# Will this change to a Trainium2 kernel pass its check?

The kernel runs 3 model parts in a row (gptneo, yuan, nllbd) on the 8 cores of one Trainium2 chip. It is written with Tile and Bass and kept as a source tree under src/, which a build step joins into one file. The check builds it, runs it in the instruction-level simulator with the race detector on, and compares the outputs with a reference. The source before the change passes.

## The change

~~~diff
--- a/src/nllbd/config.py
+++ b/src/nllbd/config.py
@@ -9,5 +9,6 @@
 QKV_BANKS = (4, 5, 6)
 SELF_BANK, SELF_TURN, SELF_MIX = 7, 2, 3
 CQ_BANK, CROSS_BANKS, CROSS_TURN, CROSS_MIX = 6, (4, 5), (2, 3), 7
+WARM_BANK = 7
 UP_BANKS, DOWN_BANKS, SUM_BANK = (4, 5), (6, 7), 4
 
--- a/src/nllbd/cross.py
+++ b/src/nllbd/cross.py
@@ -1,4 +1,4 @@
-from src.common import soft
+from src.common import soft, warm
 from src.nllbd import mixing
 from src.nllbd.config import CQ_BANK, CROSS_BANKS, CROSS_MIX, CROSS_TURN, MEM_TILES, TILES
 from src.nllbd.self_in import query
@@ -13,6 +13,7 @@
     pe.wait(q)
     s = [k.bank(b)[:, 0:384] for b in CROSS_BANKS]
     ready = [pe.mark(nc.tensor.matmul(out=s[i], lhsT=k.sb("n_q")[:], rhs=k.sb("n_ck")[:, i, :], start=True, stop=True)) for i in range(2)]
+    warm.run(k, CQ_BANK, 10)
     e, p, cv = k.sb("n_e"), k.sb("n_p"), k.sb("n_cv")
     ready = soft.rows(k, s, [e[:, i, :] for i in range(2)], [p[:, i, :] for i in range(2)], k.sb("n_stat")[:, 24:28], ready)
     groups = [([p[:, i, a * 128:a * 128 + 128] for a in range(MEM_TILES)], [cv[:, a, i, :] for a in range(MEM_TILES)]) for i in range(2)]
--- a/src/nllbd/loads.py
+++ b/src/nllbd/loads.py
@@ -10,15 +10,14 @@
 def _whole(k, name, v, n):
     w = k.ins["nllbd_" + v].rearrange("(k p) n -> p k n", p=128)
     return [k.stream.load(name, w[:, t, :], lambda x: x[:, t, :]) for t in range(n)]
-def memory(k, after):
+def first(k, after):
     k.sp.wait(*after)
     _whole(k, "n_mem", "mem", MEM_TILES)
+    _tiled(k, ("ck", "cv", "q", "k", "v"))
+    _line(k, "n_bo", "o")
 def self_weights(k, after):
-    qkv = _tiled(k, ("q", "k", "v"), after)
-    line = _line(k, "n_bo", "o")
-    _tiled(k, ("ck", "cv"))
+    k.sp.wait(*after)
     _whole(k, "n_wo", "w_o", TILES)
-    return qkv, line
 def cross_weights(k, after):
     q, = _tiled(k, ("cq",), after)
     line = _line(k, "n_bco", "co")
--- a/src/nllbd/residual.py
+++ b/src/nllbd/residual.py
@@ -10,7 +10,7 @@
         more = k.sb("y1")[:, 2 * c:2 * c + 2, :].rearrange("p r f -> p (r f)")
         points.append(k.pe.mark(k.nc.tensor.matmul(out=out, lhsT=k.sb("ident")[:], rhs=more, start=False, stop=False, skip_group_check=True)))
     return points
-def add_bias(k, line, landed):
+def add_bias(k, line, landed=None):
     k.pe.wait(landed)
     for c, out in enumerate(banks(k)):
         k.nc.tensor.matmul(out=out, lhsT=k.sb("ones")[:], rhs=k.sb(line)[:, c * 512:c * 512 + 512], start=False, stop=False, skip_group_check=True)
--- a/src/nllbd/rows.py
+++ b/src/nllbd/rows.py
@@ -1,14 +1,16 @@
-from src.common import norm, turn
+from src.common import norm, turn, warm
 from src.common.consts import EPS
 from src.common.vectors import gain
-from src.nllbd.config import TILES, TURN_BANKS
+from src.nllbd.config import TILES, TURN_BANKS, WARM_BANK
 def normed(k, pieces, which, ready):
     xn, h, stat = k.sb("n_xn"), k.sb("n_h"), k.sb("n_stat")
     p = norm.moments(k, pieces, stat, ready)
     halves = norm.centred_halves(k, [xn[:, 0:512], xn[:, 512:1024]], pieces, stat, p, EPS["nllbd"])
+    warm.run(k, WARM_BANK, 16)
     k.pe.wait(*halves)
     low = turn.blocks(k, TURN_BANKS[0], [xn[:, t::TILES] for t in range(4)])
     high = turn.blocks(k, TURN_BANKS[1], [xn[:, t::TILES] for t in range(4, 8)])
+    warm.run(k, WARM_BANK, 5)
     g, b = gain(k, "nllbd_g_" + which), gain(k, "nllbd_b_" + which)
     return turn.scaled_dve(k, TURN_BANKS[0], h, g[:, 0:4], b[:, 0:4], low) + turn.scaled_act(k, TURN_BANKS[1], h[:, 4:8, :], g[:, 4:8], b[:, 4:8], high)
 
--- a/src/nllbd/self_in.py
+++ b/src/nllbd/self_in.py
@@ -4,13 +4,12 @@
 def query(k, source, name, ready):
     k.dve.wait(ready)
     return k.dve.mark(k.nc.vector.tensor_scalar(out=k.sb("n_q")[:], in0=source, scalar1=bias(k, name), scalar2=SCALE, op0=OP.add, op1=OP.mult))
-def run(k, tiles, landed):
+def run(k, tiles):
     nc, pe, act, h = k.nc, k.pe, k.act, k.sb("n_h")
     banks = [k.bank(b)[:, 0:128] for b in QKV_BANKS]
     done = []
     for i, n in enumerate("qkv"):
         w = k.sb("n_w" + n)
-        pe.wait(landed[i])
         for t in range(TILES):
             pe.wait(tiles[t])
             a, b = (h, w) if n == "v" else (w, h)
--- a/src/nllbd/self_mix.py
+++ b/src/nllbd/self_mix.py
@@ -1,6 +1,6 @@
-from src.common import soft
+from src.common import soft, warm
 from src.nllbd import mixing
-from src.nllbd.config import SELF_BANK, SELF_MIX, SELF_TURN
+from src.nllbd.config import QKV_BANKS, SELF_BANK, SELF_MIX, SELF_TURN
 def mask(k):
     k.nc.tensor.matmul(out=k.bank(SELF_BANK)[:, 0:256], lhsT=k.sb("ident")[:], rhs=k.sb("mask")[:], start=True, stop=False)
 def run(k, q, kp, vp):
@@ -8,6 +8,7 @@
     k.pe.wait(q, kp)
     m = k.nc.tensor.matmul(out=s, lhsT=k.sb("n_q")[:], rhs=k.sb("n_kp")[:].rearrange("p h r -> p (h r)"), start=False, stop=True)
     point = k.pe.mark(m)
+    warm.run(k, QKV_BANKS[0], 10)
     pr = [p[:, i, 0:128] for i in range(2)]
     ready = soft.rows(k, [s[:, i * 128:i * 128 + 128] for i in range(2)], [e[:, i, 0:128] for i in range(2)], pr, k.sb("n_stat")[:, 24:28], [point],
                       s.rearrange("p (h r) -> p h r", h=2))
--- a/src/schedule.py
+++ b/src/schedule.py
@@ -1,8 +1,9 @@
-from src.common import consts, vectors
+from src.common import consts, vectors, warm
 from src.common.exchange import Exchange
 from src.common.kernel import Kernel
 from src.gptneo import down, loads as g_loads, norm as g_norm, plan as g_plan, reduce, up
 from src.gptneo.config import TURN_BANKS
+from src.nllbd.config import CQ_BANK, MEM_BANKS, UP_BANKS
 from src.nllbd import cross, finish, loads as n_loads, memory, mlp, plan as n_plan, residual, rows, self_in, self_mix
 from src.yuan import keys, loads as y_loads, norm as y_norm, out, plan as y_plan, project, rope, scores, soften, values
 from src.yuan.config import AHEAD, CHUNKS
@@ -26,7 +27,6 @@
         ident = consts.make(k)
         late = vectors.load_late(k)
         k.table("exp")
-        y_loads.out_weights(k)
         spread = vectors.spread_early(k, small, ident, TURN_BANKS[1])
         h = g_norm.run(k, landed, spread, ident)
         k.table("gelu")
@@ -57,8 +57,9 @@
             scored = scores.chunk(k, c, turned[c][0], qt)
             if c % 4 == 3:
                 kept += scores.keep(k, c // 4, scored, cleared)
+        y_loads.out_weights(k)
         landed = [y_loads.cache(k, "v", c, (turned[c][1],)) for c in range(CHUNKS)]
-        n_loads.memory(k, (projected,))
+        n_loads.first(k, (projected, scored))
         normed, diag = soften.rows(k, kept, new)
         weights = soften.columns(k, normed, cleared)
         values.begin(k, v, diag)
@@ -66,29 +67,28 @@
             mixed = values.chunk(k, c, landed[c], weights)
         values.finish(k, 0, mixed)
     x.gather(k.arena.peek("mix")[:, :, 0, :], k.arena.peek("y_mt")[:, 0, :])
-    with k.stage("yuan_mid"):
-        for c in (4, 5):
-            values.chunk(k, c, landed[c], weights)
-        out.run(k, 0)
-    x.gather(k.arena.peek("y1")[0:64], k.arena.peek("y_ys0")[:])
     with k.stage("yuan_late"):
-        for c in (6, 7):
+        for c in range(4, CHUNKS):
             mixed = values.chunk(k, c, landed[c], weights)
         values.finish(k, 1, mixed)
     x.gather(k.arena.peek("mix")[:, :, 1, :], k.arena.peek("y_mt")[:, 1, :])
+    with k.stage("yuan_out_early"):
+        out.run(k, 0)
+    x.gather(k.arena.peek("y1")[0:64], k.arena.peek("y_ys0")[:])
     with k.stage("yuan_out"):
         memory.turned(k)
         residual.begin(k)
         out.run(k, 1)
+        warm.run(k, MEM_BANKS[0], 16)
     x.gather(k.arena.peek("y1")[64:128], k.arena.peek("y_ys1")[:])
     with k.stage("nllbd_self"):
         ready = residual.add_first(k)
-        qkv, line = n_loads.self_weights(k, ready[:1])
+        n_loads.self_weights(k, ready[:1])
         finish.yuan(k)
         tiles = rows.normed(k, residual.banks(k), "a", ready)
         self_mix.mask(k)
-        self_mix.run(k, *self_in.run(k, tiles, qkv))
-        residual.add_bias(k, "n_bo", line)
+        self_mix.run(k, *self_in.run(k, tiles))
+        residual.add_bias(k, "n_bo")
     x.gather(k.arena.peek("mixa")[:], k.arena.peek("n_mt")[:])
     with k.stage("nllbd_memory"):
         memory.projected(k)
@@ -98,6 +98,7 @@
         tiles = rows.normed(k, residual.banks(k), "c", ready)
         cross.run(k, tiles, q)
         residual.add_bias(k, "n_bco", line)
+        warm.run(k, CQ_BANK, 16)
     nc.sync.dma_start(out=outs[0][:, :], in_=k.arena.peek("y0")[:])
     x.gather(k.arena.peek("mixc")[:], k.arena.peek("n_mt")[:])
     with k.stage("nllbd_mlp"):
@@ -105,6 +106,7 @@
         w_up, w_down = n_loads.mlp_weights(k, (come,))
         tiles = rows.normed(k, residual.banks(k), "m", ready)
         mlp.down(k, mlp.up(k, tiles, w_up), w_down)
+        warm.run(k, UP_BANKS[0], 16)
     nc.sync.dma_start(out=outs[1][:, :], in_=k.arena.peek("n_y1")[:])
     x.swap(k.arena.peek("parts1")[:], k.arena.peek("n_part")[:])
     with k.stage("nllbd_sum"):
--- a/src/yuan/config.py
+++ b/src/yuan/config.py
@@ -1,7 +1,7 @@
 TILES = 16
 CHUNKS = 8
 PAIRS = 8
-AHEAD = 5
+AHEAD = 3
 SCALE = 0.088388348
 KEY_BANKS = (0, 1, 2, 3)
 TURN_BANKS = (6, 7)
--- a/src/yuan/loads.py
+++ b/src/yuan/loads.py
@@ -5,7 +5,7 @@
     return [k.stream.load("y_w" + n, k.ins["yuan_w_" + n].rearrange("(p k) n -> p k n", k=TILES), run=512) for n in "qkv"]
 def out_weights(k):
     w = k.ins["yuan_w_o"].rearrange("(k e) n -> e k n", e=128)
-    return k.stream.group("heads", k.nc.gpsimd, [("y_wo", lambda t, j=j: t[:, j, :], w[:, j, :]) for j in range(TILES)])
+    return [k.stream.load("y_wo", w[:, j, :], lambda t: t[:, j, :]) for j in range(TILES)]
 def cache(k, which, c, after):
     source = k.ins[f"yuan_{which}_past"].rearrange("(c n b) h (s r) e -> c (b h s) n (r e)", c=CHUNKS, n=PAIRS, r=4)
     return k.stream.load(f"y_kv{c}", source[c], after=after)
~~~

## Review

The diff imports warm from src.common and calls warm.run with bank numbers such as WARM_BANK, CQ_BANK, MEM_BANKS[0] and UP_BANKS[0]. This grep asks where warm and the bank constants are defined and used in src/nllbd, so that the banks that the new matmuls write can be compared with the banks of live tiles.

~~~text
$ grep -rnE 'warm|_BANKS?\b|_TURN\b|_MIX\b|def bank' src/nllbd
src/nllbd/self_in.py:3:from src.nllbd.config import QKV_BANKS, SCALE, TILES
src/nllbd/self_in.py:9:    banks = [k.bank(b)[:, 0:128] for b in QKV_BANKS]
src/nllbd/self_mix.py:3:from src.nllbd.config import SELF_BANK, SELF_MIX, SELF_TURN
src/nllbd/self_mix.py:5:    k.nc.tensor.matmul(out=k.bank(SELF_BANK)[:, 0:256], lhsT=k.sb("ident")[:], rhs=k.sb("mask")[:], start=True, stop=False)
src/nllbd/self_mix.py:7:    s, e, p = k.bank(SELF_BANK)[:, 0:256], k.sb("n_e"), k.sb("n_p")
src/nllbd/self_mix.py:15:    return mixing.run(k, [(pr, values)], ready, [vp], (SELF_TURN,), SELF_MIX, "nllbd_b_v")
src/nllbd/cross.py:3:from src.nllbd.config import CQ_BANK, CROSS_BANKS, CROSS_MIX, CROSS_TURN, MEM_TILES, TILES
src/nllbd/cross.py:7:    out = k.bank(CQ_BANK)[:, 0:128]
src/nllbd/cross.py:14:    s = [k.bank(b)[:, 0:384] for b in CROSS_BANKS]
src/nllbd/cross.py:19:    return mixing.run(k, groups, ready, [], CROSS_TURN, CROSS_MIX, "nllbd_b_cv")
src/nllbd/config.py:5:ROW_BANKS = (0, 1)
src/nllbd/config.py:6:TURN_BANKS = (2, 3)
src/nllbd/config.py:7:MEM_BANKS = (4, 5, 6)
src/nllbd/config.py:8:CK_BANK, CV_BANK = 7, 4
src/nllbd/config.py:9:QKV_BANKS = (4, 5, 6)
src/nllbd/config.py:10:SELF_BANK, SELF_TURN, SELF_MIX = 7, 2, 3
src/nllbd/config.py:11:CQ_BANK, CROSS_BANKS, CROSS_TURN, CROSS_MIX = 6, (4, 5), (2, 3), 7
src/nllbd/config.py:12:UP_BANKS, DOWN_BANKS, SUM_BANK = (4, 5), (6, 7), 4
src/nllbd/mlp.py:4:from src.nllbd.config import DOWN_BANKS, HIDDEN, TILES, UP_BANKS
src/nllbd/mlp.py:10:        out = k.bank(UP_BANKS[m // 2])[:, m % 2 * 128:m % 2 * 128 + 128]
src/nllbd/mlp.py:17:                source, bj = k.bank(UP_BANKS[m // 2])[:, j % 2 * 128:j % 2 * 128 + 128], b[:, j:j + 1]
src/nllbd/mlp.py:27:    for c, bank in enumerate(DOWN_BANKS):
src/nllbd/rows.py:4:from src.nllbd.config import TILES, TURN_BANKS
src/nllbd/rows.py:10:    low = turn.blocks(k, TURN_BANKS[0], [xn[:, t::TILES] for t in range(4)])
src/nllbd/rows.py:11:    high = turn.blocks(k, TURN_BANKS[1], [xn[:, t::TILES] for t in range(4, 8)])
src/nllbd/rows.py:13:    return turn.scaled_dve(k, TURN_BANKS[0], h, g[:, 0:4], b[:, 0:4], low) + turn.scaled_act(k, TURN_BANKS[1], h[:, 4:8, :], g[:, 4:8], b[:, 4:8], high)
src/nllbd/memory.py:4:from src.nllbd.config import CK_BANK, CV_BANK, MEM_BANKS, MEM_TILES, TILES
src/nllbd/memory.py:8:        p = turn.blocks(k, MEM_BANKS[a], [mem[:, a, t::TILES] for t in range(TILES)])
src/nllbd/memory.py:10:        points.append(evac.copy(k, lane, memt[:, :, a * 128:a * 128 + 128], k.half(MEM_BANKS[a]).rearrange("p (t r) -> p t r", t=TILES), p))
src/nllbd/memory.py:18:    out = k.bank(CK_BANK)[:, 0:384]
src/nllbd/memory.py:27:    out = k.bank(CV_BANK)[:, 0:384].rearrange("p (a f) -> p a f", a=MEM_TILES)
src/nllbd/finish.py:3:from src.nllbd.config import SUM_BANK
src/nllbd/finish.py:9:    total = k.bank(SUM_BANK)[:, 0:128]
src/nllbd/residual.py:1:from src.nllbd.config import ROW_BANKS, TILES
src/nllbd/residual.py:2:def banks(k):
src/nllbd/residual.py:3:    return [k.bank(b) for b in ROW_BANKS]
~~~

The grep covered src/nllbd and gave the banks: MEM_BANKS is (4, 5, 6), CK_BANK is 7, CV_BANK is 4, QKV_BANKS is (4, 5, 6); it did not show warm. In memory.py lines 8-10 MEM_BANKS[a] is filled by turn.blocks and read by evac.copy, and the diff warms MEM_BANKS[0] after memory.turned. Which engines and waits surround those accesses in memory.py?

~~~text
$ cat -n src/nllbd/memory.py | sed -n '1,40p'
1	from src.common import evac, turn
2	from src.common.vectors import bias
3	from src.common.kinds import FN, OP
4	from src.nllbd.config import CK_BANK, CV_BANK, MEM_BANKS, MEM_TILES, TILES
5	def turned(k):
6	    mem, memt, points = k.sb("n_mem"), k.sb("n_memt"), []
7	    for a in range(MEM_TILES):
8	        p = turn.blocks(k, MEM_BANKS[a], [mem[:, a, t::TILES] for t in range(TILES)])
9	        lane = k.act if a == 1 else k.dve
10	        points.append(evac.copy(k, lane, memt[:, :, a * 128:a * 128 + 128], k.half(MEM_BANKS[a]).rearrange("p (t r) -> p t r", t=TILES), p))
11	    return points
12	def clear(k):
13	    for n in ("n_ck", "n_cv", "n_kp", "n_vp"):
14	        p = k.pool.mark(k.nc.gpsimd.memset(k.sb(n)[:], 0.0))
15	    return p
16	def projected(k):
17	    nc, memt = k.nc, k.sb("n_memt")
18	    out = k.bank(CK_BANK)[:, 0:384]
19	    for t in range(TILES):
20	        m = nc.tensor.matmul(out=out, lhsT=k.sb("n_wck")[:, t, :], rhs=memt[:, t, :], start=t == 0, stop=t == TILES - 1)
21	    p = k.pe.mark(m)
22	    ck, b = k.sb("n_ck"), bias(k, "nllbd_b_ck")
23	    k.dve.wait(p)
24	    k.dve.mark(nc.vector.tensor_scalar(out=ck[0:64, 0, :], in0=out[0:64], scalar1=b[0:64], scalar2=None, op0=OP.add))
25	    k.act.wait(p)
26	    k.act.mark(nc.scalar.activation(out=ck[64:128, 1, :], in_=out[64:128], func=FN.Identity, bias=b[64:128], scale=1.0))
27	    out = k.bank(CV_BANK)[:, 0:384].rearrange("p (a f) -> p a f", a=MEM_TILES)
28	    for a in range(MEM_TILES):
29	        for t in range(TILES):
30	            m = nc.tensor.matmul(out=out[:, a, :], lhsT=memt[:, t, a * 128:a * 128 + 128], rhs=k.sb("n_wcv")[:, t, :],
31	                                 start=a == t == 0, stop=t == TILES - 1, skip_group_check=True)
32	    k.dve.wait(k.pe.mark(m))
33	    for i in range(2):
34	        own = slice(i * 64, i * 64 + 64)
35	        k.dve.mark(nc.vector.tensor_copy(out=k.sb("n_cv")[:, :, i, own], in_=out[:, :, own]))
~~~

The lines show that memory.turned returns the points of its three copies, on DVE for a = 0 and 2 and on ACT for a = 1, while the diff calls it without using them, and that projected reads n_wck and n_wcv with no explicit wait in lines 16-35. The diff puts warm.run on MEM_BANKS[0] after out.run. What does src/common/warm.py write, and does it wait for anything?

~~~text
$ cat -n src/common/warm.py | sed -n '1,40p'
1	def run(k, bank, n):
2	    for _ in range(n):
3	        m = k.nc.tensor.matmul(out=k.bank(bank)[:, 0:256], lhsT=k.sb("ident")[:], rhs=k.sb("mask")[:], start=True, stop=True, skip_group_check=True)
4	    k.pe.mark(m)
~~~

warm.run makes no explicit wait: lines 1-4 write columns 0 to 255 of a bank from ident and mask with start=True, then mark PE. Open hazards are overwrites of banks still being read and loads now without a wait. From k.bank, k.sb, k.stage and mark: how does src/common/kernel.py create dependencies and stages?

~~~text
$ cat -n src/common/kernel.py | sed -n '1,80p'
1	from contextlib import contextmanager
2	from src.common.arena import Arena
3	from src.common.banks import Banks
4	from src.common.lane import Lane
5	from src.common.stream import Stream
6	class Kernel:
7	    def __init__(self, tc, ins, outs, stack):
8	        nc = tc.nc
9	        self.tc, self.nc, self.ins, self.outs = tc, nc, ins, outs
10	        self.arena, self.banks = Arena(nc, stack), Banks(nc)
11	        self.sb, self.bank, self.half = self.arena.__getitem__, self.banks.floats, self.banks.halves
12	        self.pe, self.act = Lane(tc, "pe", nc.tensor), Lane(tc, "act", nc.scalar)
13	        self.dve, self.pool = Lane(tc, "dve", nc.vector), Lane(tc, "pool", nc.gpsimd)
14	        self.sp = Lane(tc, "sp", nc.sync)
15	        self.lanes = [self.pe, self.act, self.dve, self.pool, self.sp]
16	        self.section, self.done = 0, None
17	        self.stream = Stream(self)
18	        self.tables = {"exp": "natural_log_exp_and_others", "gelu": "gelu_apprx_tanh_and_others"}
19	    def lists(self, point, *tensors):
20	        self.done.setdefault((point.sem, point.value), []).extend(t[:] for t in tensors)
21	    def ends(self, point, *names):
22	        self.named.update(names)
23	        self.lists(point, *(self.arena.peek(n) for n in names))
24	    def table(self, which):
25	        self.nc.scalar.preload_act_table_set(self.tables[which])
26	    @contextmanager
27	    def stage(self, name):
28	        self.section += 1
29	        self.done, self.named = {}, set()
30	        for lane in self.lanes:
31	            lane.restart(self.section)
32	        self.stream.restart()
33	        self.arena.used.clear()
34	        self.banks.used.clear()
35	        with self.tc.tile_critical(name=name, done=self.done):
36	            yield
37	            last = [(lane.sem, lane.count) for lane in self.lanes if lane.count]
38	            used = [self.arena.peek(n) for n in sorted(self.arena.used - self.named)] + [self.banks.banks[i] for i in sorted(self.banks.used)]
39	            for key in last:
40	                self.done.setdefault(key, []).extend(t[:] for t in used)
~~~

kernel.py lines 26-40 open each stage as a tile_critical section, with lanes restarted and the tiles and banks used attached to final lane counts; inside a stage only explicit waits were seen. A warm.run on a bank that another engine reads earlier in the same stage therefore calls for an order of PE behind that reader. Which accesses and stage boundaries stand between memory.projected, the normed rows and the other warmed banks in src/schedule.py?

~~~text
$ cat -n src/schedule.py | sed -n '48,122p'
48	        qt, new = rope.run(k, qk)
49	        k.pool.wait(projected)
50	        k.pool.mark(nc.gpsimd.memset(k.sb("y_spad")[:], 0.0))
51	        cleared = k.pool.mark(nc.gpsimd.memset(k.sb("y_blk")[:], 0.0))
52	        memory.clear(k)
53	        kept = []
54	        for c in range(CHUNKS):
55	            if c + AHEAD < CHUNKS:
56	                turned.append(keys.turn_chunk(k, c + AHEAD, landed[c + AHEAD], free))
57	            scored = scores.chunk(k, c, turned[c][0], qt)
58	            if c % 4 == 3:
59	                kept += scores.keep(k, c // 4, scored, cleared)
60	        landed = [y_loads.cache(k, "v", c, (turned[c][1],)) for c in range(CHUNKS)]
61	        n_loads.memory(k, (projected,))
62	        normed, diag = soften.rows(k, kept, new)
63	        weights = soften.columns(k, normed, cleared)
64	        values.begin(k, v, diag)
65	        for c in range(4):
66	            mixed = values.chunk(k, c, landed[c], weights)
67	        values.finish(k, 0, mixed)
68	    x.gather(k.arena.peek("mix")[:, :, 0, :], k.arena.peek("y_mt")[:, 0, :])
69	    with k.stage("yuan_mid"):
70	        for c in (4, 5):
71	            values.chunk(k, c, landed[c], weights)
72	        out.run(k, 0)
73	    x.gather(k.arena.peek("y1")[0:64], k.arena.peek("y_ys0")[:])
74	    with k.stage("yuan_late"):
75	        for c in (6, 7):
76	            mixed = values.chunk(k, c, landed[c], weights)
77	        values.finish(k, 1, mixed)
78	    x.gather(k.arena.peek("mix")[:, :, 1, :], k.arena.peek("y_mt")[:, 1, :])
79	    with k.stage("yuan_out"):
80	        memory.turned(k)
81	        residual.begin(k)
82	        out.run(k, 1)
83	    x.gather(k.arena.peek("y1")[64:128], k.arena.peek("y_ys1")[:])
84	    with k.stage("nllbd_self"):
85	        ready = residual.add_first(k)
86	        qkv, line = n_loads.self_weights(k, ready[:1])
87	        finish.yuan(k)
88	        tiles = rows.normed(k, residual.banks(k), "a", ready)
89	        self_mix.mask(k)
90	        self_mix.run(k, *self_in.run(k, tiles, qkv))
91	        residual.add_bias(k, "n_bo", line)
92	    x.gather(k.arena.peek("mixa")[:], k.arena.peek("n_mt")[:])
93	    with k.stage("nllbd_memory"):
94	        memory.projected(k)
95	    with k.stage("nllbd_cross"):
96	        come, ready = residual.add_projected(k, "mixa", "n_wo")
97	        q, line = n_loads.cross_weights(k, (come,))
98	        tiles = rows.normed(k, residual.banks(k), "c", ready)
99	        cross.run(k, tiles, q)
100	        residual.add_bias(k, "n_bco", line)
101	    nc.sync.dma_start(out=outs[0][:, :], in_=k.arena.peek("y0")[:])
102	    x.gather(k.arena.peek("mixc")[:], k.arena.peek("n_mt")[:])
103	    with k.stage("nllbd_mlp"):
104	        come, ready = residual.add_projected(k, "mixc", "n_wco")
105	        w_up, w_down = n_loads.mlp_weights(k, (come,))
106	        tiles = rows.normed(k, residual.banks(k), "m", ready)
107	        mlp.down(k, mlp.up(k, tiles, w_up), w_down)
108	    nc.sync.dma_start(out=outs[1][:, :], in_=k.arena.peek("n_y1")[:])
109	    x.swap(k.arena.peek("parts1")[:], k.arena.peek("n_part")[:])
110	    with k.stage("nllbd_sum"):
111	        finish.add_up(k)
112	    x.gather(k.arena.peek("y2")[:], k.arena.peek("n_ys")[:])
113	    with k.stage("nllbd_out"):
114	        finish.out(k)
115	    nc.sync.dma_start(out=outs[2][:, :], in_=k.arena.peek("n_out")[:])
~~~

schedule.py lines 93-95 give memory.projected its own stage, apart from rows.normed, while lines 79-82 put memory.turned, residual.begin and out.run in one stage whose returned points are dropped. MEM_BANKS[0] is bank 4, read by a DVE copy in memory.py line 10. From out.run: does src/yuan/out.py make PE wait on that copy before warm.run overwrites bank 4?

~~~text
$ cat -n src/yuan/out.py | sed -n '1,40p'
1	from src.common import evac
2	from src.yuan.config import OUT_BANKS
3	def run(k, half):
4	    nc, mix, wo, out = k.nc, k.sb("mix"), k.sb("y_wo"), k.bank(OUT_BANKS[half])[0:64, 0:256]
5	    for j in range(16):
6	        m = nc.tensor.matmul(out=out, lhsT=mix[:, j // 2, half, j % 2 * 64:j % 2 * 64 + 64], rhs=wo[:, j, :], start=j == 0, stop=j == 15)
7	    evac.copy(k, k.dve, k.sb(f"y_ys{half}")[:], out, k.pe.mark(m))
~~~

out.py lines 3-7 run 16 matmuls into OUT_BANKS[half] and let only DVE copy after the PE mark; no PE wait on an earlier DVE copy stands there. The remaining step on PE between memory.turned and warm.run in that stage is residual.begin. Does src/nllbd/residual.py make PE wait on DVE, and does add_bias with landed=None reach a wait?

~~~text
$ cat -n src/nllbd/residual.py | sed -n '1,40p'
1	from src.nllbd.config import ROW_BANKS, TILES
2	def banks(k):
3	    return [k.bank(b) for b in ROW_BANKS]
4	def begin(k):
5	    for c, out in enumerate(banks(k)):
6	        k.nc.tensor.matmul(out=out, lhsT=k.sb("ident")[:], rhs=k.sb("y0")[:, c * 512:c * 512 + 512], start=True, stop=False, skip_group_check=True)
7	def add_first(k):
8	    points = []
9	    for c, out in enumerate(banks(k)):
10	        more = k.sb("y1")[:, 2 * c:2 * c + 2, :].rearrange("p r f -> p (r f)")
11	        points.append(k.pe.mark(k.nc.tensor.matmul(out=out, lhsT=k.sb("ident")[:], rhs=more, start=False, stop=False, skip_group_check=True)))
12	    return points
13	def add_bias(k, line, landed):
14	    k.pe.wait(landed)
15	    for c, out in enumerate(banks(k)):
16	        k.nc.tensor.matmul(out=out, lhsT=k.sb("ones")[:], rhs=k.sb(line)[:, c * 512:c * 512 + 512], start=False, stop=False, skip_group_check=True)
17	def add_projected(k, box, weights):
18	    mix, w, points = k.sb(box), k.sb(weights), []
19	    for c, out in enumerate(banks(k)):
20	        for t in range(TILES):
21	            if c == 0 and t == 1:
22	                come = k.pe.mark(m)
23	            m = k.nc.tensor.matmul(out=out, lhsT=mix[:, t, :], rhs=w[:, t, c * 512:c * 512 + 512], start=False, stop=t == TILES - 1, skip_group_check=True)
24	        points.append(k.pe.mark(m))
25	    return come, points
~~~

residual.begin, lines 4-6, makes no wait, so nothing read so far lets PE wait on the bank 4 copy; add_bias calls k.pe.wait(landed), which would pass None. Left to settle are turn.blocks, evac.copy, Lane.wait and the stream's waits. Where over src/common are waits, marks and restarts defined, and does turn.blocks contain a wait?

~~~text
$ grep -rnE 'wait|def (blocks|copy|mark|wait|restart|load|group)|is None|is not None' src/common
src/common/soft.py:5:    dve.wait(ready[0])
src/common/soft.py:6:    if shared is not None:
src/common/soft.py:9:        dve.wait(ready[i])
src/common/soft.py:12:        act.wait(tops[i])
src/common/soft.py:15:        dve.wait(p)
src/common/soft.py:16:        dve.wait(dve.mark(nc.vector.reciprocal(out=total, in_=total)))
src/common/turn.py:2:def blocks(k, bank, sources):
src/common/turn.py:9:    dve.wait(ready)
src/common/turn.py:10:    shift = lambda i: dict(scalar2=bias[:, i:i + 1], op1=OP.add) if bias is not None else dict(scalar2=None)
src/common/turn.py:15:    act.wait(ready)
src/common/turn.py:16:    how = lambda i: dict(func=FN.Identity, bias=bias[:, i:i + 1]) if bias is not None else dict(func=FN.Copy)
src/common/norm.py:6:        dve.wait(point)
src/common/norm.py:8:    dve.wait(p)
src/common/norm.py:12:    act.wait(ready)
src/common/norm.py:14:    act.wait(p)
src/common/norm.py:17:    k.dve.wait(ready)
src/common/norm.py:22:    dve.wait(ready)
src/common/norm.py:25:    act.wait(root, minus)
src/common/norm.py:26:    act.wait(act.mark(nc.scalar.activation(out=stat[:, 3:4], in_=stat[:, 3:4], func=FN.Copy, scale=stat[:, 2:3])))
src/common/stream.py:10:    def restart(self):
src/common/stream.py:12:    def load(self, name, source, part=None, after=(), run=None):
src/common/stream.py:17:            k.sp.wait(Point(sem, self.counts[slot], k.section))
src/common/stream.py:18:        k.sp.wait(*after)
src/common/stream.py:25:    def group(self, label, engine, loads):
src/common/evac.py:1:def copy(k, lane, out, source, ready):
src/common/evac.py:2:    lane.wait(ready)
src/common/lane.py:10:    def restart(self, section):
src/common/lane.py:12:    def mark(self, instruction):
src/common/lane.py:16:    def wait(self, *points):
src/common/lane.py:18:            if p is not None and p.section == self.section and self.seen.get(p.sem.num, 0) < p.value:
src/common/lane.py:19:                self.engine.wait_ge(p.sem, p.value)
src/common/consts.py:11:    pool.wait(p)
src/common/consts.py:17:    dve.wait(square)
src/common/consts.py:21:    dve.wait(dve.mark(nc.vector.tensor_reduce(out=k.sb("slots_f")[:], in_=rows, axis=AX.X, op=OP.add)))
src/common/consts.py:25:    pool.wait(p)
src/common/vectors.py:20:def load_early(k):
src/common/vectors.py:22:def load_late(k):
src/common/vectors.py:31:    pe.wait(landed, ident)
src/common/vectors.py:34:    dve.wait(landed)
src/common/vectors.py:36:    dve.wait(p)
(44 lines in all)
~~~

turn.blocks, defined at src/common/turn.py line 2, has no wait; evac.copy makes only its lane wait, and Lane.wait skips None, so add_bias(landed=None) is harmless as a wait. The bank 4 hazard stays. Next is whether earlier n_w loads and later y_wo share bytes: over src/, which lines place these tiles and name OUT_BANKS and the mask?

~~~text
$ grep -rnE '"y_wo|"n_wc?[kvqo]"|"n_w[ko]|n_bo|n_mem\b|y_kv|"y_w"|"mask"|OUT_BANKS =|offset|addr|place|def (take|lay|plan|put)' src
src/gptneo/plan.py:2:def place(arena):
src/nllbd/self_mix.py:5:    k.nc.tensor.matmul(out=k.bank(SELF_BANK)[:, 0:256], lhsT=k.sb("ident")[:], rhs=k.sb("mask")[:], start=True, stop=False)
src/nllbd/cross.py:11:        m = nc.tensor.matmul(out=out, lhsT=k.sb("n_wcq")[:, t, :], rhs=h[:, t, :], start=t == 0, stop=t == TILES - 1)
src/nllbd/plan.py:3:def place(arena):
src/nllbd/plan.py:4:    arena.plan("keys", 0, *((f"n_w{n}", [128, 8, 128], BF) for n in ("q", "k", "v", "cq", "ck", "cv")), ("n_wo", [128, 8, 1024], BF),
src/nllbd/plan.py:5:               ("n_wco", [128, 8, 1024], BF), ("n_up", [128, 8, 512], BF), ("n_down", [128, 4, 1024], BF), ("n_bo", [1, 1024], BF), ("n_bco", [1, 1024], BF))
src/nllbd/plan.py:6:    arena.plan("near", 0, ("n_mem", [128, 3, 1024], BF), ("n_memt", [128, 8, 384], BF), ("n_ck", [128, 2, 384], BF), ("n_cv", [128, 3, 2, 128], BF),
src/nllbd/memory.py:6:    mem, memt, points = k.sb("n_mem"), k.sb("n_memt"), []
src/nllbd/memory.py:20:        m = nc.tensor.matmul(out=out, lhsT=k.sb("n_wck")[:, t, :], rhs=memt[:, t, :], start=t == 0, stop=t == TILES - 1)
src/nllbd/memory.py:30:            m = nc.tensor.matmul(out=out[:, a, :], lhsT=memt[:, t, a * 128:a * 128 + 128], rhs=k.sb("n_wcv")[:, t, :],
src/nllbd/loads.py:15:    _whole(k, "n_mem", "mem", MEM_TILES)
src/nllbd/loads.py:18:    line = _line(k, "n_bo", "o")
src/nllbd/loads.py:20:    _whole(k, "n_wo", "w_o", TILES)
src/nllbd/loads.py:25:    _whole(k, "n_wco", "w_co", TILES)
src/schedule.py:15:    consts.place(k.arena)
src/schedule.py:16:    vectors.place(k.arena)
src/schedule.py:17:    g_plan.place(k.arena)
src/schedule.py:18:    y_plan.place(k.arena)
src/schedule.py:19:    n_plan.place(k.arena)
src/schedule.py:91:        residual.add_bias(k, "n_bo", line)
src/schedule.py:96:        come, ready = residual.add_projected(k, "mixa", "n_wo")
src/schedule.py:104:        come, ready = residual.add_projected(k, "mixc", "n_wco")
src/common/warm.py:3:        m = k.nc.tensor.matmul(out=k.bank(bank)[:, 0:256], lhsT=k.sb("ident")[:], rhs=k.sb("mask")[:], start=True, stop=True, skip_group_check=True)
src/common/arena.py:17:        at = nc.lookup_mloc(hold).addr
src/common/arena.py:21:    def plan(self, region, at, *rows):
src/common/arena.py:28:            self.tensors[name] = self.nc.alloc_sbuf_tensor_at(name, shape, dtype, offset=self.start[region] + at)
src/common/consts.py:4:def place(arena):
src/common/consts.py:6:               ("mask", [128, 256], BF), ("ones", [1, 128], BF), ("slots_f", [128, 16], F32), ("slots", [128, 16], BF), ("eps", [128, 2], F32))
src/common/consts.py:9:    ident_f, mask = k.sb("ident_f"), k.sb("mask")
src/common/vectors.py:8:def place(arena):
src/build.py:3:The modules import each other as usual, by full path: "from src.common.arena import place", "from src.common import arena".
src/build.py:20:    return SRC.parent / (module.replace(".", "/") + ".py")
src/build.py:47:        self.prefix = "" if name == "src.main" else name.removeprefix("src.").replace(".", "_") + "__"
src/build.py:89:            self.edits.append((n.lineno, n.col_offset, n.end_col_offset, new))
src/build.py:95:                self.edit(n.lineno, n.col_offset, n.id, new)
src/build.py:103:                        self.edits.append((a.lineno, a.col_offset, a.end_col_offset, f"{a.name} as {self.prefix}{short}"))
src/build.py:105:                        self.edits.append((a.lineno, a.col_offset, a.end_col_offset, f"{a.name}, {short} as {self.prefix}{short}"))
src/build.py:108:            self.edits.append((n.lineno, n.col_offset, n.end_col_offset, "global " + ", ".join(self.prefix + x for x in n.names)))
src/build.py:112:            self.edit(n.lineno, line.index(n.name.encode(), line.index(b"class " if isinstance(n, ast.ClassDef) else b"def ", n.col_offset) + 4), n.name, self.prefix + n.name)
src/build.py:181:    def place(name):
(55 lines in all)
~~~

src/nllbd/plan.py lines 4-5 place n_wq, n_wk, n_wv, n_wcq, n_wck, n_wcv, n_wo and n_bo in the region keys from offset 0, while consts.py line 6 gives mask its own place; the first 40 lines did not show OUT_BANKS or the Yuan placements. schedule.py line 18 calls y_plan.place. Which Yuan tiles lie in region keys and where does y_wo lie?

~~~text
$ cat -n src/yuan/plan.py | sed -n '1,40p'
1	from src.common.kinds import BF, F32
2	from src.yuan.config import CHUNKS, PAIRS
3	KB = 1024
4	def place(arena):
5	    arena.plan("flow", 0, *((f"y_kv{c}", [128, PAIRS, 512], BF) for c in range(CHUNKS)))
6	    arena.plan("keys", 0, ("y_kt", [128, 64, 4, 128], BF))
7	    arena.plan("near", 0, *((f"y_w{n}", [128, 16, 256], BF) for n in "qkvo"))
8	    arena.plan("work", 0, ("y_h", [128, 16, 128], BF), ("y_qk", [128, 4, 2, 64], F32), ("y_t1", [128, 4, 2, 64], F32), ("y_t2", [128, 4, 2, 64], F32),
9	               ("y_rot", [128, 4, 2, 64], BF), ("y_qt", [128, 64, 2, 2], BF), ("y_dg", [128, 2, 128], BF), ("y_pe", [128, 4, 2, 32], F32),
10	               ("y_pn", [128, 4, 2, 2, 32], BF), ("y_mt", [128, 2, 128], BF), ("y_vnew", [128, 2, 128], BF))
11	    arena.plan("work", 0, ("y_spad", [128, 4, 128], F32), ("y_blk", [128, 64, 4, 4], BF), ("y_ys0", [64, 256], BF), ("y_ys1", [64, 256], BF))
12	    arena.plan("work", 6 * KB, ("y_sq1", [128, 1024], BF), ("y_sq2", [128, 1024], BF))
13	    arena.plan("fixed", 7 * KB - 64, ("y_stat", [128, 16], F32))
14	    arena.plan("mail", 8 * KB, ("mix", [128, 8, 2, 128], BF), ("y1", [128, 8, 256], BF))
~~~

plan.py lines 6-7 put y_kt, 128 by 64 by 4 by 128 bfloat16, in keys from offset 0, and y_wo fourth in near; early n_w loads thus land on y_kt bytes, so scored must cover its readers. The diff also sends y_wo through stream.load, which the earlier grep showed waiting at stream.py lines 17-18. How are stream slots and counts arranged?

~~~text
$ cat -n src/common/stream.py | sed -n '1,50p'
1	from src.common.lane import Point
2	RING = 12
3	class Stream:
4	    def __init__(self, k):
5	        self.k = k
6	        self.sems = [k.tc.alloc_semaphore(f"load{i}") for i in range(RING)]
7	        self.groups = {}
8	        self.turn = 0
9	        self.restart()
10	    def restart(self):
11	        self.counts = [0] * RING
12	    def load(self, name, source, part=None, after=(), run=None):
13	        k, slot = self.k, self.turn % RING
14	        self.turn += 1
15	        sem = self.sems[slot]
16	        if self.counts[slot]:
17	            k.sp.wait(Point(sem, self.counts[slot], k.section))
18	        k.sp.wait(*after)
19	        tensor = k.arena.peek(name)
20	        k.nc.sync.dma_start(out=part(tensor) if part else tensor[:], in_=source, max_dma_last_dim=run).then_inc(sem, 16)
21	        self.counts[slot] += 16
22	        point = Point(sem, self.counts[slot], k.section)
23	        k.lists(point, tensor)
24	        return point
25	    def group(self, label, engine, loads):
26	        k, tensors = self.k, {}
27	        sem = self.groups[label] = k.tc.alloc_semaphore(label)
28	        for name, part, source in loads:
29	            t = tensors.setdefault(name, k.arena.peek(name))
30	            engine.dma_start(out=part(t), in_=source).then_inc(sem, 16)
31	        point = Point(sem, 16 * len(loads), k.section)
32	        k.lists(point, *tensors.values())
33	        return point
~~~

stream.py lines 12-24 make SP wait for the previous load of a slot before its reuse and list each tensor at its load's point, so slot counts stay unambiguous within a stage; the slot reuse of the added loads remains on SP. The open question is whether scored covers the reads of y_kt, whose bytes the early n_w loads overwrite. What does scores.chunk in src/yuan/scores.py read and return?

~~~text
$ cat -n src/yuan/scores.py | sed -n '1,50p'
1	from src.common import evac
2	from src.yuan.config import CHUNKS, PAIRS, SCORE_BANKS
3	HALF = CHUNKS // 2
4	def bank(k, half):
5	    return k.bank(SCORE_BANKS[half]).rearrange("p (n a q) -> p n a q", a=4, q=4)
6	def chunk(k, c, keys, queries):
7	    nc, kt, qt, out = k.nc, k.sb("y_kt"), k.sb("y_qt"), bank(k, c // HALF)
8	    k.pe.wait(queries, *keys)
9	    for n in range(PAIRS):
10	        for a in range(4):
11	            first, last = c % HALF == n == a == 0, c % HALF == HALF - 1 and n == PAIRS - 1 and a == 3
12	            m = nc.tensor.matmul(out=out[:, c % HALF * PAIRS + n, a, :], lhsT=kt[:, c * PAIRS + n, a, :],
13	                                 rhs=qt[:, c * PAIRS + n].rearrange("e b h -> e (b h)"), start=first, stop=last, skip_group_check=True)
14	    p = k.pe.mark(m)
15	    if c == 0:
16	        k.ends(p, "y_kt")
17	    return p
18	def keep(k, half, scored, cleared):
19	    spad, source, n = k.sb("y_spad"), bank(k, half), HALF * PAIRS
20	    points = []
21	    for q in range(4):
22	        lane = k.dve if q < 2 else k.act
23	        lane.wait(cleared)
24	        rows = slice(32 * q, 32 * q + 32)
25	        out = spad[rows].rearrange("p a (n b) -> p b n a", b=2)[:, q // 2, half * n:half * n + n, :]
26	        points.append(evac.copy(k, lane, out, source[rows, :, :, q], scored))
27	    return points
~~~

scores.chunk reads y_kt on PE and returns the mark of its last matmul, so SP's wait on the last chunk's scored covers the y_kt readers. That closes the early weight overwrite. One unclosed hazard is bank 4 in stage yuan_out: memory.py line 10 reads it on DVE, and no PE wait was found before warm.run. How does the check judge the changed kernel?

## Verdict

1. The change adds warm.run matmuls, loads the nllbd weights ck, cv, q, k and v and the line n_bo in an earlier stage, moves y_wo to the stream, moves chunks 4 and 5 into yuan_late and out.run(k, 0) into a stage of its own, and sets AHEAD to 3.
2. Early weights lie in region keys over y_kt (nllbd/plan.py:4, yuan/plan.py:6). n_loads.first makes SP wait for the last scored, the PE mark after the y_kt matmuls (scores.py:8-17). Closed.
3. Slot reuse waits on SP for the slot's earlier load (stream.py:16-17). Lane.wait skips None (lane.py:18), so add_bias without a point is no failure.
4. Bank 7: memory.projected has its own stage, nllbd_memory (schedule.py:93-95), apart from rows.normed. self_mix warms bank 4 after the PE wait on q and kp, cross warms bank 6 after the wait on q.
5. Bank 4 in yuan_out: memory.turned fills MEM_BANKS[0] and DVE copies it to n_memt (memory.py:7-10). Before, nothing in that stage was seen to rewrite it. Now warm.run writes its columns 0 to 255 on PE (warm.py:1-4).
6. PE steps between are turn.blocks, residual.begin (residual.py:4-6) and out.run (out.py:3-7). None waits for the DVE copy, whose point is dropped at schedule.py:80; evac.copy waits only on its lane. Nothing orders write after read. This risk weighs most and likely fires.
7. Left open: turning with AHEAD 3, cross-stage tracking of early loads, OUT_BANKS, and the mlp readers of bank 4.

Forecast: data race.

## The check

~~~text
tile_stack_gptneo_yuan_nllbd.py: 47 modules, 1067 lines
E   concourse.bass_interp.WorkerRaceCondition: Worker process crashed during simulation: 1 (exit code 1), 2 (exit code 1), 3 (exit code 1), 4 (exit code 1), 5 (exit code 1), 6 (exit code 1), 7 (exit code 1), 8 (exit code 1)
E   Worker 1 raised bass_rust.PsumBankConflict: PSUM bank conflict (core 0): PE WRITE(bank4) and the earlier DVE READ(bank4) both use PSUM bank 4, partitions 0-31, and nothing orders them: the earlier instruction is DVE instruction #89 and engine PE is only synchronized with DVE instructions through #87. Two engines may not access one 2048-byte PSUM bank within the same 32-partition quadrant at the same time, reads included and whether or not their bytes overlap (here partitions 0-127 on DVE and 0-127 on PE): the bank is one single-ported RAM per partition and the hardware does not arbitrate. On trn2 the NEFF runs to completion and NRT reports TRAINIUM_NC_ERROR_TYPE_PSUM_COLLISION (NRT_EXEC_COMPLETED_WITH_ERR, code 1004), a colliding read can return corrupted data and a colliding Activation or DVE write is mostly dropped; measured for every pairing of a PE write, an Activation read or write and a DVE read or write in one block, clean across quadrants and across banks. Order the two with a semaphore wait, or put them on different banks. (neuron-cc's scheduler fences such pairs, in a p
E   Prior Instruction I-1878 : DVE TensorCopy wait:S[dve]>=88 out=[dt.bfloat16@timed_kernel/n_memt_171_set:[[3072, 128], [384, 8], [1, 128]]] in=[dt.bfloat16@bank4_set:[[1024, 128], [1, 1024]]]  update:S[dve]++1 layer=timed_kernel
E   Current Instruction I-1919 :  PE Matmult out=[dt.float32@bank4_set:[[512, 128], [1, 256]]] in=[dt.bfloat16@timed_kernel/mask_100_set:[[256, 128], [1, 256]], dt.bfloat16@timed_kernel/ident_97_set:[[128, 128], [1, 128]]] start_tensor_calc=True stop_tensor_calc=True tile_size=(128, 128) tile_position=(0, 0)  layer=timed_kernel
E   Prior READ AP: PhysicalAccessPattern(ap=[[1024, 128], [1, 1024]], offset=0, dtype=dt.bfloat16, dynamic_ap_info=None, memref='bank4', memsetref='bank4_set', shape_register=None, bass_ap=None)
E   Current WRITE AP: PhysicalAccessPattern(ap=[[512, 128], [1, 256]], offset=0, dtype=dt.float32, dynamic_ap_info=None, memref='bank4', memsetref='bank4_set', shape_register=None, bass_ap=None)
E   Prior Instruction Traceback:
E     File "test_sim_stack_gptneo_yuan_nllbd.py", line 1161, in test_tile_stack_gptneo_yuan_nllbd
E       _rtest()
E     File "test_sim_stack_gptneo_yuan_nllbd.py", line 867, in test_tile_stack_gptneo_yuan_nllbd
E       _ret = tile_stack_gptneo_yuan_nllbd_kernel(tc, ins, outs)
E     File "src/main.py:9, in tile_stack_gptneo_yuan_nllbd_kernel
E       schedule__run(tc, ins, outs, stack)
E     File "src/schedule.py:79, in schedule__run
E       nllbd_memory__turned(k)
E     File "src/nllbd/memory.py:10, in nllbd_memory__turned
E       points.append(common_evac__copy(k, lane, memt[:, :, a * 128:a * 128 + 128], k.half(nllbd_config__MEM_BANKS[a]).rearrange("p (t r) -> p t r", t=nllbd_config__TILES), p))
E     File "src/common/evac.py:3, in common_evac__copy
E       return lane.mark(k.nc.vector.tensor_copy(out=out, in_=source) if lane is k.dve else k.nc.scalar.copy(out=out, in_=source))
E   Current Instruction Traceback:
E     File "test_sim_stack_gptneo_yuan_nllbd.py", line 1161, in test_tile_stack_gptneo_yuan_nllbd
E       _rtest()
E     File "test_sim_stack_gptneo_yuan_nllbd.py", line 867, in test_tile_stack_gptneo_yuan_nllbd
E       _ret = tile_stack_gptneo_yuan_nllbd_kernel(tc, ins, outs)
E     File "src/main.py:9, in tile_stack_gptneo_yuan_nllbd_kernel
E       schedule__run(tc, ins, outs, stack)
E     File "src/schedule.py:82, in schedule__run
E       common_warm__run(k, nllbd_config__MEM_BANKS[0], 16)
E     File "src/common/warm.py:3, in common_warm__run
E       m = k.nc.tensor.matmul(out=k.bank(bank)[:, 0:256], lhsT=k.sb("ident")[:], rhs=k.sb("mask")[:], start=True, stop=True, skip_group_check=True)
E   (The other workers' errors are in this exception's `raised`, and on stderr.)
1 failed
~~~

## Finding the cause

The run answers the question: a PE write of bank 4 in warm.run, schedule.py line 82, meets an unordered DVE read of bank 4, the copy into n_memt from memory.turned. A PE wait would belong before warm.run, but if out.run's own bank were also 4, that copy would remain unordered. Which banks does src/yuan/config.py give OUT_BANKS and the other Yuan stages?

~~~text
$ grep -rnE BANK src/yuan/config.py
6:KEY_BANKS = (0, 1, 2, 3)
7:TURN_BANKS = (6, 7)
8:QK_BANK, V_BANK, Q_BANK = 4, 5, 6
9:SCORE_BANKS = (4, 5)
10:FOLD_BANK, BACK_BANK = 6, 7
11:MIX_BANKS = (0, 1)
12:OUT_BANKS = (2, 3)
~~~

The run's message named only the bank 4 conflict in stage yuan_out. The diff also adds warm.run on UP_BANKS[0], which is bank 4, after mlp.down in stage nllbd_mlp, and the first review left its readers open. Does src/nllbd/mlp.py make PE wait on the readers of the UP_BANKS before that warm.run?

~~~text
$ cat -n src/nllbd/mlp.py | sed -n '1,45p'
1	from src.common import evac
2	from src.common.vectors import bias
3	from src.common.kinds import FN, OP
4	from src.nllbd.config import DOWN_BANKS, HIDDEN, TILES, UP_BANKS
5	def up(k, tiles, landed):
6	    nc, pe, h, hid, w, b = k.nc, k.pe, k.sb("n_h"), k.sb("n_hid"), k.sb("n_up"), bias(k, "nllbd_b_up")
7	    points = []
8	    pe.wait(landed)
9	    for m in range(HIDDEN):
10	        out = k.bank(UP_BANKS[m // 2])[:, m % 2 * 128:m % 2 * 128 + 128]
11	        for t in range(TILES):
12	            pe.wait(tiles[t])
13	            i = nc.tensor.matmul(out=out, lhsT=w[:, t, m * 128:m * 128 + 128], rhs=h[:, t, :], start=t == 0 and m % 2 == 0, stop=t == TILES - 1, skip_group_check=True)
14	        if m % 2 == 1:
15	            p = pe.mark(i)
16	            for j in (m - 1, m):
17	                source, bj = k.bank(UP_BANKS[m // 2])[:, j % 2 * 128:j % 2 * 128 + 128], b[:, j:j + 1]
18	                if m == 1:
19	                    k.act.wait(p)
20	                    points.append(k.act.mark(nc.scalar.activation(out=hid[:, j, :], in_=source, func=FN.Relu, bias=bj, scale=1.0)))
21	                else:
22	                    k.dve.wait(p)
23	                    points.append(k.dve.mark(nc.vector.tensor_scalar(out=hid[:, j, :], in0=source, scalar1=bj, scalar2=0.0, op0=OP.add, op1=OP.max)))
24	    return points
25	def down(k, ready, landed):
26	    nc, hid, w, part = k.nc, k.sb("n_hid"), k.sb("n_down"), k.sb("n_part")
27	    for c, bank in enumerate(DOWN_BANKS):
28	        for m in range(HIDDEN):
29	            k.pe.wait(ready[m], landed[m])
30	            i = nc.tensor.matmul(out=k.bank(bank), lhsT=hid[:, m, :], rhs=w[:, m, c * 512:c * 512 + 512], start=m == 0, stop=m == HIDDEN - 1)
31	        out = part[:, 4 * c:4 * c + 4, :].rearrange("p a b -> p (a b)")
32	        evac.copy(k, k.dve if c == 0 else k.act, out, k.bank(bank), k.pe.mark(i))
~~~

OUT_BANKS is (2, 3), so out.run does not touch bank 4, and mlp.py lines 25-30 make PE wait on all four points that mlp.up returns before the warm matmuls on UP_BANKS[0]. self_mix also warms QKV_BANKS[0], bank 4, after waiting on q and kp. Which reader of bank 4 does src/nllbd/self_in.py create, and is its point the q that PE waits on?

~~~text
$ cat -n src/nllbd/self_in.py | sed -n '1,40p'
1	from src.common.vectors import bias
2	from src.common.kinds import FN, OP
3	from src.nllbd.config import QKV_BANKS, SCALE, TILES
4	def query(k, source, name, ready):
5	    k.dve.wait(ready)
6	    return k.dve.mark(k.nc.vector.tensor_scalar(out=k.sb("n_q")[:], in0=source, scalar1=bias(k, name), scalar2=SCALE, op0=OP.add, op1=OP.mult))
7	def run(k, tiles):
8	    nc, pe, act, h = k.nc, k.pe, k.act, k.sb("n_h")
9	    banks = [k.bank(b)[:, 0:128] for b in QKV_BANKS]
10	    done = []
11	    for i, n in enumerate("qkv"):
12	        w = k.sb("n_w" + n)
13	        for t in range(TILES):
14	            pe.wait(tiles[t])
15	            a, b = (h, w) if n == "v" else (w, h)
16	            m = nc.tensor.matmul(out=banks[i], lhsT=a[:, t, :], rhs=b[:, t, :], start=t == 0, stop=t == TILES - 1)
17	        done.append(pe.mark(m))
18	    q = query(k, banks[0], "nllbd_b_q", done[0])
19	    act.wait(done[1])
20	    b = bias(k, "nllbd_b_k")
21	    for i in range(2):
22	        own = slice(i * 64, i * 64 + 64)
23	        kp = act.mark(nc.scalar.activation(out=k.sb("n_kp")[own, i, :], in_=banks[1][own], func=FN.Identity, bias=b[own], scale=1.0))
24	    k.dve.wait(done[2])
25	    for i in range(2):
26	        own = slice(i * 64, i * 64 + 64)
27	        vp = k.dve.mark(nc.vector.tensor_copy(out=k.sb("n_vp")[:, i, own], in_=banks[2][:, own]))
28	    return q, kp, vp
~~~

self_in.py line 18 shows q is the DVE read of QKV bank 4, and self_mix waits on q and kp before warm.run, so that bank 4 pair is ordered. rows.normed now warms bank 7 in stage nllbd_self, after finish.yuan. Does finish.yuan in src/nllbd/finish.py touch a PSUM bank?

~~~text
$ cat -n src/nllbd/finish.py | sed -n '1,30p'
1	from src.common import evac, sums
2	from src.common.kinds import OP
3	from src.nllbd.config import SUM_BANK
4	from src.nllbd.residual import banks
5	def yuan(k):
6	    more = k.sb("y1")[:].rearrange("p r f -> p (r f)")
7	    k.pool.mark(k.nc.gpsimd.tensor_tensor(out=k.sb("n_y1")[:], in0=k.sb("y0")[:], in1=more, op=OP.add))
8	def add_up(k):
9	    total = k.bank(SUM_BANK)[:, 0:128]
10	    p = sums.add_parts(k, total, "parts1", 128, [(k.sb("ones")[:], k.sb("n_bd")[:])])
11	    evac.copy(k, k.dve, k.sb("n_ys")[:], total, p)
12	def out(k):
13	    for c, x in enumerate(banks(k)):
14	        y = k.sb("y2")[:, 4 * c:4 * c + 4, :].rearrange("p r f -> p (r f)")
15	        k.dve.mark(k.nc.vector.tensor_tensor(out=k.sb("n_out")[:, c * 512:c * 512 + 512], in0=x, in1=y, op=OP.add))
~~~

finish.yuan, lines 5-7, uses GpSimd on SBUF and no PSUM bank, so it adds no reader of bank 7. The patch is to keep the point of the first memory.turned copy and let PE wait on it just before the warm matmuls. How do the changed lines of stage yuan_out in src/schedule.py read?

~~~text
$ cat -n src/schedule.py | sed -n '60,112p'
60	        y_loads.out_weights(k)
61	        landed = [y_loads.cache(k, "v", c, (turned[c][1],)) for c in range(CHUNKS)]
62	        n_loads.first(k, (projected, scored))
63	        normed, diag = soften.rows(k, kept, new)
64	        weights = soften.columns(k, normed, cleared)
65	        values.begin(k, v, diag)
66	        for c in range(4):
67	            mixed = values.chunk(k, c, landed[c], weights)
68	        values.finish(k, 0, mixed)
69	    x.gather(k.arena.peek("mix")[:, :, 0, :], k.arena.peek("y_mt")[:, 0, :])
70	    with k.stage("yuan_late"):
71	        for c in range(4, CHUNKS):
72	            mixed = values.chunk(k, c, landed[c], weights)
73	        values.finish(k, 1, mixed)
74	    x.gather(k.arena.peek("mix")[:, :, 1, :], k.arena.peek("y_mt")[:, 1, :])
75	    with k.stage("yuan_out_early"):
76	        out.run(k, 0)
77	    x.gather(k.arena.peek("y1")[0:64], k.arena.peek("y_ys0")[:])
78	    with k.stage("yuan_out"):
79	        memory.turned(k)
80	        residual.begin(k)
81	        out.run(k, 1)
82	        warm.run(k, MEM_BANKS[0], 16)
83	    x.gather(k.arena.peek("y1")[64:128], k.arena.peek("y_ys1")[:])
84	    with k.stage("nllbd_self"):
85	        ready = residual.add_first(k)
86	        n_loads.self_weights(k, ready[:1])
87	        finish.yuan(k)
88	        tiles = rows.normed(k, residual.banks(k), "a", ready)
89	        self_mix.mask(k)
90	        self_mix.run(k, *self_in.run(k, tiles))
91	        residual.add_bias(k, "n_bo")
92	    x.gather(k.arena.peek("mixa")[:], k.arena.peek("n_mt")[:])
93	    with k.stage("nllbd_memory"):
94	        memory.projected(k)
95	    with k.stage("nllbd_cross"):
96	        come, ready = residual.add_projected(k, "mixa", "n_wo")
97	        q, line = n_loads.cross_weights(k, (come,))
98	        tiles = rows.normed(k, residual.banks(k), "c", ready)
99	        cross.run(k, tiles, q)
100	        residual.add_bias(k, "n_bco", line)
101	        warm.run(k, CQ_BANK, 16)
102	    nc.sync.dma_start(out=outs[0][:, :], in_=k.arena.peek("y0")[:])
103	    x.gather(k.arena.peek("mixc")[:], k.arena.peek("n_mt")[:])
104	    with k.stage("nllbd_mlp"):
105	        come, ready = residual.add_projected(k, "mixc", "n_wco")
106	        w_up, w_down = n_loads.mlp_weights(k, (come,))
107	        tiles = rows.normed(k, residual.banks(k), "m", ready)
108	        mlp.down(k, mlp.up(k, tiles, w_up), w_down)
109	        warm.run(k, UP_BANKS[0], 16)
110	    nc.sync.dma_start(out=outs[1][:, :], in_=k.arena.peek("n_y1")[:])
111	    x.swap(k.arena.peek("parts1")[:], k.arena.peek("n_part")[:])
112	    with k.stage("nllbd_sum"):
~~~

Lines 79-82 of src/schedule.py show memory.turned's points dropped and warm.run on MEM_BANKS[0] last on PE in stage yuan_out. The patch keeps the points and lets PE wait on points[0], the DVE copy from bank 4, after out.run and before the warm matmuls. Does the check then pass, or does another conflict appear?

The message is a PsumBankConflict on bank 4: the PE matmul I-1919 of warm.run, called at src/schedule.py line 82 for MEM_BANKS[0], meets the DVE copy I-1878 into n_memt, which memory.turned makes at src/nllbd/memory.py line 10. That copy is DVE instruction 89, while PE is synchronized with DVE only through 87. Within stage yuan_out, turn.blocks fills bank 4 on PE, evac.copy makes DVE wait for PE, and PE goes on through residual.begin and out.run without any wait on that DVE copy. The added warm.run call at line 82 set it off, since it rewrites bank 4 after the copy was issued and without an order.

~~~diff
--- a/src/schedule.py
+++ b/src/schedule.py
@@ -76,9 +76,10 @@
         out.run(k, 0)
     x.gather(k.arena.peek("y1")[0:64], k.arena.peek("y_ys0")[:])
     with k.stage("yuan_out"):
-        memory.turned(k)
+        copied = memory.turned(k)
         residual.begin(k)
         out.run(k, 1)
+        k.pe.wait(copied[0])
         warm.run(k, MEM_BANKS[0], 16)
     x.gather(k.arena.peek("y1")[64:128], k.arena.peek("y_ys1")[:])
     with k.stage("nllbd_self"):
~~~

The check likely passes: PE waits for the first n_memt copy before the 16 warm matmuls write bank 4, and DVE can finish that copy without waiting for anything PE does later, so no cycle is expected. The later warm calls likely raise no conflict.

~~~text
tile_stack_gptneo_yuan_nllbd.py: 47 modules, 1068 lines
Relative error of output 0 in the simulator: 2.825e-03
Relative error of output 1 in the simulator: 4.174e-03
Relative error of output 2 in the simulator: 6.459e-03
1 passed
~~~

The fix was run again with one part left out at a time (lines of the changed kernel):
- src/schedule.py:79: needed; without it: E   NameError: name 'copied' is not defined
- src/schedule.py:82: needed; without it: E   concourse.bass_interp.WorkerRaceCondition: Worker process crashed during simulation: 1 (exit code 1), 2 (exit code 1), 3 (exit code 1), 4 (exit code 1), 5 (exit code 1), 6 (exit code 1), 7 (exit c

## Why

In stage yuan_out, memory.turned (src/nllbd/memory.py lines 7-10) fills bank 4 on PE and has DVE copy it into n_memt. The change adds warm.run on MEM_BANKS[0], bank 4, at src/schedule.py line 82; line 79 drops the copies' points, and residual.begin, out.run and warm.run hold no PE wait. The run stopped with PsumBankConflict: that DVE read was instruction 89, and PE was synchronized with DVE only through 87. With k.pe.wait(copied[0]) before warm.run the check passed; with that line alone left out it ended in WorkerRaceCondition, its printed message cut before any bank.

Dropping the copies' points held while no later PE matmul in yuan_out wrote bank 4 and failed once warm.run did; with a PE wait on the bank 4 copy's point before warm.run, the check passed.

Read before the verdict: src/nllbd/memory.py:1-40, src/common/warm.py:1-40, src/common/kernel.py:1-80, src/schedule.py:48-122, src/yuan/out.py:1-40, src/nllbd/residual.py:1-40, src/yuan/plan.py:1-40, src/common/stream.py:1-50, src/yuan/scores.py:1-50.
